# Will this change to a Trainium2 kernel pass its check?

The kernel runs 4 model parts in a row (eva02, gmlpl, whispd, pythia410) on the 8 cores of one Trainium2 chip. It is written with Tile and Bass and kept as a source tree under src/, which a build step joins into one file. The check builds it, runs it in the instruction-level simulator with the race detector on, and compares the outputs with a reference. The source before the change passes.

## The change

~~~diff
--- a/src/eva02/load.py
+++ b/src/eva02/load.py
@@ -25,6 +25,10 @@
     whole("eva02.wo", ins["eva02_w_o"].rearrange("(k p) n -> p k n", p=128))
     for key in ("gate", "up"):
         whole("eva02.w" + key, ins[f"eva02_w_{key}"].rearrange("(p c) n -> p c n", c=CH))
+def later(kit):
+    def whole(name, src):
+        kit.stream.add(name, lambda: [(kit.buf(name)[:], src)])
+    ins = kit.ins
     kit.stream.add("gmlpl.wpos", lambda: [(kit.buf("gmlpl.wpos")[:], ins["gmlpl_w_pos0"].rearrange("(t p) s -> p t s", p=128))])
     src = ins["eva02_w_down"].rearrange("(k p) n -> p k n", p=HP)
     whole("eva02.wslice", src[:, :, bass.ds(kit.pid * 128, 128)])
--- a/src/eva02/plan.py
+++ b/src/eva02/plan.py
@@ -22,8 +22,8 @@
         ("v", (P, KT, P), BF16, "e.qkv", "e.attend"),
         ("wo", (P, CORES, D), BF16, "e.qkv", "e.mix"),
         *((f"w{n}", (P, CH, HT * HP), BF16, "e.qkv", "e.mlp") for n in ("gate", "up")),
-        *((f"wdown#{k}", (HP, 4, D), BF16, "e.qkv", "e.down") for k in range(2 * HT)),
-        ("wslice", (HP, HCH, P), BF16, "e.qkv", "e.mix"),
+        *((f"wdown#{k}", (HP, 4, D), BF16, "e.mix", "e.down") for k in range(2 * HT)),
+        ("wslice", (HP, HCH, P), BF16, "e.mix", "e.mix"),
         ("own12", (2, P), FP32, "e.mix", "e.mlp"),
         ("two12", (2, 2, P), BF16, "e.mix", "e.mlp"),
         ("s1", (OWN, D), FP32, "e.mix", "e.down"),
--- a/src/gmlpl/plan.py
+++ b/src/gmlpl/plan.py
@@ -23,12 +23,12 @@
 def bufs():
     c = LAST["c"]
     one = [
-        ("wu", (P, CH, CHANNELS), BF16, "e.mlp", c),
-        ("wv", (P, CH, CHANNELS), BF16, "e.mlp", c),
+        ("wu", (P, CH, CHANNELS), BF16, "g.in", c),
+        ("wv", (P, CH, CHANNELS), BF16, "g.in", c),
         ("wout", (P, M, D), BF16, "g.in", c),
         ("pick2", (OWN, 2, 96 + 84), BF16, "g.out", c),
         ("pick1", (OWN, 664), BF16, "g.out", c),
-        ("wpos", (P, 4, N), BF16, "e.qkv", "e.mix"),
+        ("wpos", (P, 4, N), BF16, "e.mix", "e.mix"),
         ("wT", (P, len(SOURCES), N), BF16, "e.mix", c),
         ("rs", (33, 2, N), BF16, "g.in", "g.in"),
         ("rsf", (33, N), FP32, "g.in", "g.in"),
--- a/src/pythia410/load.py
+++ b/src/pythia410/load.py
@@ -2,18 +2,19 @@
 def angles(kit):
     tile = kit.buf("pythia410.angle")
     return [(tile[:, i, :], kit.ins["pythia410_" + n][:, :].to_broadcast([B, ROT])) for i, n in enumerate(("cos", "sin"))]
+def cache(kit, n):
+    tile, src = kit.buf(f"pythia410.{n}raw"), kit.ins[f"pythia410_{n}_past"].rearrange("b h s e -> s b h e")
+    return [(tile[:, b : b + 12, 64 * h : 64 * h + 64], src[:, b : b + 12, h, :]) for b in range(0, B, 12) for h in range(2)]
+def keys(kit):
+    kit.stream.add("pythia410.kraw", lambda: cache(kit, "k"))
 def stream(kit):
     add, ins = kit.stream.add, kit.ins
-    def cache(n):
-        tile, src = kit.buf(f"pythia410.{n}raw"), ins[f"pythia410_{n}_past"].rearrange("b h s e -> s b h e")
-        return [(tile[:, b : b + 12, 64 * h : 64 * h + 64], src[:, b : b + 12, h, :]) for b in range(0, B, 12) for h in range(2)]
     def qkv():
         tile = kit.buf("pythia410.wqkv")
         return [(tile[:, :, i, :], ins["pythia410_w_" + n].rearrange("(p c) n -> p c n", c=CH)) for i, n in enumerate("qkv")]
     def whole(name, src):
         add("pythia410." + name, lambda: [(kit.buf("pythia410." + name)[:], src)])
-    add("pythia410.kraw", lambda: cache("k"))
-    add("pythia410.vraw", lambda: cache("v"))
+    add("pythia410.vraw", lambda: cache(kit, "v"))
     add("pythia410.wqkv", qkv)
     whole("wup", ins["pythia410_w_up"].rearrange("(p c) n -> p c n", c=CH))
     whole("wo", ins["pythia410_w_o"][:, :])
--- a/src/pythia410/plan.py
+++ b/src/pythia410/plan.py
@@ -16,10 +16,10 @@
 )
 def bufs():
     one = [
-        ("kraw", (P, B, P), BF16, "w.cross", "p.attend"),
+        ("kraw", (P, B, P), BF16, "e.mlp", "g.out"),
         ("vraw", (P, B, P), BF16, "w.cross", "p.attend"),
-        ("kT", (P, B, PAST + 1), BF16, "w.cross", "p.attend"),
-        ("qd", (P, B, B), BF16, "w.cross", "p.attend"),
+        ("kT", (P, B, PAST + 1), BF16, "e.down", "p.attend"),
+        ("qd", (P, B, B), BF16, "e.down", "p.attend"),
         ("wqkv", (P, CH, 3, P), BF16, "w.cross", "p.attend"),
         ("wo", (P, D), BF16, "w.mlp", "p.out"),
         ("wup", (P, CH, 512), BF16, "w.mlp", "p.out"),
--- a/src/schedule.py
+++ b/src/schedule.py
@@ -68,7 +68,7 @@
     kit.nc.gpsimd.memset(kit.buf("vec.rows")[:], 0.0)
     kit.stream.now(kit.nc.sync, ["vec.rows"], BLOCKS.moves(kit))
     e_load.owned(kit)
-    for load in (e_load.stream, w_load.source, g_load.stream, w_load.stream, p_load.stream):
+    for load in (e_load.stream, w_load.source, e_load.later, p_load.keys, g_load.stream, w_load.stream, p_load.stream):
         load(kit)
 def vectors(kit):
     sp, load = kit.nc.sync, kit.stream.now
@@ -86,37 +86,39 @@
 def eva02(kit, fill, pump, gates):
     kit.ropes = Ring(kit.arena, "eva02.rope", 4)
     enter(kit, "e.qkv")
-    pump("eva02.wup")
+    pump("whispd.wcv")
     vectors(kit)
-    pump("eva02.wdown#3")
     fill.chain(e_qkv.run(kit))
     e_boot.blanks(kit)
     e_plan.COLS.widen(kit)
     fill.add("q", e_qkv.rest_of_q(kit))
     fill.add("turn", w_prep.turn_memory(kit, 6))
     fill.finish("q", "turn")
+    w_prep.send_memory(kit)
     enter(kit, "e.attend")
     BLOCKS.turn(kit, 7)
     fill.chain(e_attend.run(kit))
     enter(kit, "e.mix")
+    fill.add("source", w_prep.source(kit, 6))
+    fill.spend(7.0)
+    fill.chain(e_mix.run(kit, 0, 2, lambda: fill.spend(3.0)), lambda: pump("eva02.wdown#1", gates["e.mix"]))
     g_prep.lower(kit)
-    fill.chain(e_mix.run(kit, 0, 2, lambda: warm.idle(kit, 3.5)))
     fill.chain(e_terms.make(kit, 6))
     fill.chain(g_prep.turn(kit, Banks(kit.arena, 6, 2)))
-    warm.idle(kit, 2.5, 5)
+    warm.idle(kit, 1.5, 5)
     enter(kit, "e.mlp")
-    fill.chain(e_mlp.run(kit, (0, 6)), lambda: pump("gmlpl.wu", gates["e.mlp"]))
-    w_prep.send_memory(kit)
+    fill.chain(e_mlp.run(kit, (0, 6)), lambda: pump("pythia410.kraw", gates["e.mlp"]))
     fill.chain(e_terms.spread(kit, 7))
-    fill.add("source", w_prep.source(kit, 6))
+    fill.add("keys", p_prep.keys(kit, 6))
     enter(kit, "e.down")
     fill.chain(e_down.run(kit, 0, 2))
 def gmlpl(kit, fill, pump, gates):
     gb, gc = g_config.PARTS
     enter(kit, "g.in")
     g_plan.COLS.widen(kit)
+    pump("gmlpl.wout", gates["e.down"])
     fill.chain(g_inproj.gather(kit, Banks(kit.arena, 2, 2), lambda: fill.spend(3.0)))
-    fill.spend(3.5)
+    fill.spend(4.5)
     g_inproj.arrange(kit, gb, "dve")
     fill.chain(g_inproj.side_half(kit, gb, Banks(kit.arena, 0, 2), g_config.SOURCES[:2], 0.0), lambda: pump("whispd.wv", gates["g.in.b"]))
     fill.chain(g_inproj.gate_half(kit, gb, Banks(kit.arena, 2, 2)))
@@ -137,6 +139,7 @@
     fill.add("mask", w_prep.causal(kit, 6))
 def whispd(kit, fill, pump, gates, y0):
     _, gc = g_config.PARTS
+    fill.finish("source", "keys")
     enter(kit, "w.self")
     kit.consts.turned_rows(kit)
     fill.finish("mask")
@@ -144,11 +147,9 @@
     fill.add("gmlp", g_inproj.gate_half(kit, gc, Banks(kit.arena, 6, 2)), g_gate.run(kit, gc, 6, 3.0, False), *others[0], g_out.wait(4.0), *others[1])
     fill.chain(w_self.run(kit))
     pump("whispd.wco2", gates["w.heads.q"])
-    fill.finish("source")
     enter(kit, "w.cross")
     fill.chain(w_cross.run(kit, lambda: kit.wires.gather(y0[:, :, :], kit.buf("eva02.y")[:], "R p f -> S R p f")))
-    pump("pythia410.kraw", gates["w.heads.cq"])
-    fill.add("keys", p_prep.keys(kit, 6))
+    pump("pythia410.vraw", gates["w.heads.cq"])
     results.split_rows(kit, kit.outs[0], y0, [(row, 0, 8, j, n) for row, n, j in e_config.PIECES])
     enter(kit, "w.mlp")
     pump("pythia410.wqkv", gates["w.wco"])
@@ -158,7 +159,7 @@
     for row, at in ((48, 0), (0, 48)):
         kit.nc.sync.dma_start(out=kit.outs[2][row : row + 48, :], in_=y2[at : at + 48, :768])
     p_plan.COLS.widen(kit)
-    fill.finish("gmlp", "keys")
+    fill.finish("gmlp")
 def pythia410(kit, fill, y1):
     enter(kit, "p.attend")
     fill.chain(p_qkv.run(kit))
--- a/src/whispd/plan.py
+++ b/src/whispd/plan.py
@@ -18,14 +18,14 @@
     + [(n, "whispd_" + n, D, as_row) for n in ("b_o", "b_co")],
 )
 def bufs():
-    heads = [("w" + n, (P, CH, TRIO), BF16, "e.mlp" if n in ("ck", "cv") else "g.in", "w.self" if n in ("ck", "cv") else "w.self" if n in "qkv" else "w.cross") for n in ("q", "k", "v", "cq", "ck", "cv")]
+    heads = [("w" + n, (P, CH, TRIO), BF16, "e.qkv" if n in ("ck", "cv") else "g.in", "g.out" if n in ("ck", "cv") else "w.self" if n in "qkv" else "w.cross") for n in ("q", "k", "v", "cq", "ck", "cv")]
     one = heads + [
         ("mem", (96, 2, D), BF16, "boot", "e.attend"),
         ("memT", (P, CH, PART), BF16, "boot", "e.down"),
-        ("wcv2", (P, CH, P), BF16, "e.mlp", "w.self"),
-        ("bcv2", (1, P), BF16, "e.mlp", "w.self"),
-        ("ckT", (P, MEM), BF16, "e.mlp", "w.cross"),
-        ("cv", (P, KT, P), BF16, "e.mlp", "w.cross"),
+        ("wcv2", (P, CH, P), BF16, "e.mix", "w.self"),
+        ("bcv2", (1, P), BF16, "e.mix", "w.self"),
+        ("ckT", (P, MEM), BF16, "e.mix", "w.cross"),
+        ("cv", (P, KT, P), BF16, "e.mix", "w.cross"),
         ("wo", (P, 4, D), BF16, "g.out", "w.cross"),
         ("wo2", (HD, 4, D), BF16, "g.out", "w.cross"),
         ("wco", (P, 4, D), BF16, "w.self", "w.mlp"),
@@ -49,7 +49,7 @@
         ("part", (N, D), BF16, "w.mlp", "w.mlp"),
         ("sum", (N, SLICE), BF16, "w.mlp", "w.mlp"),
     ]
-    one += [("two", (P, 2, CH, PART), BF16, "e.mlp", "w.self")]
+    one += [("two", (P, 2, CH, PART), BF16, "e.mix", "w.self")]
     return [Buf("whispd." + n, *rest) for n, *rest in one] + COLS.plan()
 def landing():
     return [
~~~

## Review

The diff moves whispd source preparation, pythia410 keys and some loads earlier and changes lifetimes in four plan files. The hunks of src/schedule.py set the new order; what do its whole eva02 function and its gmlpl function up to line 129 run, and where does each enter, pump and fill call there stand before the change?

~~~text
$ cat -n src/schedule.py | sed -n '50,129p'
50	        kit.stream = Stream(kit)
51	        kit.fill.idle = lambda us: warm.idle(kit, us)
52	        y0 = tc.nc.dram_tensor("y0_all", [CORES, 80, e_config.D], BF16)
53	        y1 = tc.nc.dram_tensor("y1_all", [416, CORES, g_config.SLICE], BF16)
54	        kit.mem = tc.nc.dram_tensor("mem_all", [CORES, 128, 6, 192], BF16)
55	        dsts = [kit.buf(b.name)[:] for b in landing] + [y0[:, :, :], y1[:, :, :], kit.mem[:, :, :, :]]
56	        kit.wires = stack.enter_context(exchange.opened(tc, dsts, 48))
57	        stack.enter_context(tc.manual_schedule())
58	        begin(kit)
59	        layers(kit, y0, y1)
60	def enter(kit, stage):
61	    kit.arena.now = stage
62	def begin(kit):
63	    kit.consts = consts.Consts(kit)
64	    kit.consts.warm(kit)
65	    warm.idle(kit, 4.5)
66	    e_load.first(kit)
67	    w_load.memory(kit)
68	    kit.nc.gpsimd.memset(kit.buf("vec.rows")[:], 0.0)
69	    kit.stream.now(kit.nc.sync, ["vec.rows"], BLOCKS.moves(kit))
70	    e_load.owned(kit)
71	    for load in (e_load.stream, w_load.source, g_load.stream, w_load.stream, p_load.stream):
72	        load(kit)
73	def vectors(kit):
74	    sp, load = kit.nc.sync, kit.stream.now
75	    load(sp, ["rows"], [*e_plan.ROWS.moves(kit), *g_plan.ROWS.moves(kit), *w_plan.HEAD_ROWS.moves(kit), *w_plan.ROWS.moves(kit), *p_plan.ROWS.moves(kit)])
76	    load(sp, ["gmlpl.cols"], g_plan.COLS.moves(kit))
77	    load(sp, ["whispd.cols"], w_plan.COLS.moves(kit))
78	    load(sp, ["pythia410.cols"], p_plan.COLS.moves(kit))
79	    load(sp, ["pythia410.angle"], p_load.angles(kit))
80	def layers(kit, y0, y1):
81	    fill, pump, gates = kit.fill, kit.stream.pump, kit.gates
82	    eva02(kit, fill, pump, gates)
83	    gmlpl(kit, fill, pump, gates)
84	    whispd(kit, fill, pump, gates, y0)
85	    pythia410(kit, fill, y1)
86	def eva02(kit, fill, pump, gates):
87	    kit.ropes = Ring(kit.arena, "eva02.rope", 4)
88	    enter(kit, "e.qkv")
89	    pump("eva02.wup")
90	    vectors(kit)
91	    pump("eva02.wdown#3")
92	    fill.chain(e_qkv.run(kit))
93	    e_boot.blanks(kit)
94	    e_plan.COLS.widen(kit)
95	    fill.add("q", e_qkv.rest_of_q(kit))
96	    fill.add("turn", w_prep.turn_memory(kit, 6))
97	    fill.finish("q", "turn")
98	    enter(kit, "e.attend")
99	    BLOCKS.turn(kit, 7)
100	    fill.chain(e_attend.run(kit))
101	    enter(kit, "e.mix")
102	    g_prep.lower(kit)
103	    fill.chain(e_mix.run(kit, 0, 2, lambda: warm.idle(kit, 3.5)))
104	    fill.chain(e_terms.make(kit, 6))
105	    fill.chain(g_prep.turn(kit, Banks(kit.arena, 6, 2)))
106	    warm.idle(kit, 2.5, 5)
107	    enter(kit, "e.mlp")
108	    fill.chain(e_mlp.run(kit, (0, 6)), lambda: pump("gmlpl.wu", gates["e.mlp"]))
109	    w_prep.send_memory(kit)
110	    fill.chain(e_terms.spread(kit, 7))
111	    fill.add("source", w_prep.source(kit, 6))
112	    enter(kit, "e.down")
113	    fill.chain(e_down.run(kit, 0, 2))
114	def gmlpl(kit, fill, pump, gates):
115	    gb, gc = g_config.PARTS
116	    enter(kit, "g.in")
117	    g_plan.COLS.widen(kit)
118	    fill.chain(g_inproj.gather(kit, Banks(kit.arena, 2, 2), lambda: fill.spend(3.0)))
119	    fill.spend(3.5)
120	    g_inproj.arrange(kit, gb, "dve")
121	    fill.chain(g_inproj.side_half(kit, gb, Banks(kit.arena, 0, 2), g_config.SOURCES[:2], 0.0), lambda: pump("whispd.wv", gates["g.in.b"]))
122	    fill.chain(g_inproj.gate_half(kit, gb, Banks(kit.arena, 2, 2)))
123	    fill.chain(g_prep.terms(kit, Banks(kit.arena, 6, 2)))
124	    enter(kit, "g.gate")
125	    g_inproj.arrange(kit, gc, "act")
126	    fill.chain(g_gate.run(kit, gb, 0, 0.0, True))
127	    enter(kit, "g.out")
128	    g_prep.picks(kit)
129	    w_plan.COLS.widen(kit)
~~~

The result shows g_prep.lower before e_mix.run and the fill of w_prep.source added inside e.mlp before the change. The reordered pumps and fills rest on Stream, kit.fill, gates and Banks; in which files and lines are their classes and the uses of gates?

~~~text
$ grep -rnE 'class |gates\[|def (pump|chain|spend|finish|source|send_memory|turn_memory|lower|keys|idle|slot)\b|gates =' src
src/gmlpl/config.py:11:class Part:
src/gmlpl/config.py:25:class Out:
src/gmlpl/prep.py:7:def lower(kit):
src/schedule.py:81:    fill, pump, gates = kit.fill, kit.stream.pump, kit.gates
src/schedule.py:108:    fill.chain(e_mlp.run(kit, (0, 6)), lambda: pump("gmlpl.wu", gates["e.mlp"]))
src/schedule.py:121:    fill.chain(g_inproj.side_half(kit, gb, Banks(kit.arena, 0, 2), g_config.SOURCES[:2], 0.0), lambda: pump("whispd.wv", gates["g.in.b"]))
src/schedule.py:130:    pump("whispd.wo2", gates["g.gate.b"])
src/schedule.py:146:    pump("whispd.wco2", gates["w.heads.q"])
src/schedule.py:150:    pump("pythia410.kraw", gates["w.heads.cq"])
src/schedule.py:154:    pump("pythia410.wqkv", gates["w.wco"])
src/schedule.py:156:    pump("pythia410.wdown", gates["w.sum"])
src/common/warm.py:3:def idle(kit, us, bank=7):
src/common/interleave.py:2:class Work(float):
src/common/interleave.py:4:class Wait(float):
src/common/interleave.py:7:class Filler:
src/common/interleave.py:12:class Fillers:
src/common/interleave.py:31:    def spend(self, us):
src/common/interleave.py:42:    def finish(self, *names):
src/common/interleave.py:47:    def chain(self, steps, then=None):
src/common/kit.py:3:class Kit:
src/common/arena.py:6:class Buf:
src/common/arena.py:51:class Arena:
src/common/arena.py:76:class Banks:
src/common/arena.py:83:class Ring:
src/common/stream.py:3:class Stream:
src/common/stream.py:17:    def pump(self, last, gate=None):
src/common/consts.py:17:class Consts:
src/common/vectors.py:3:class Columns:
src/common/vectors.py:26:class Rows:
src/common/vectors.py:46:class Blocks:
src/common/matmul.py:2:def chain(kit, out, pairs, tile_position=None, start=True, stop=True):
src/common/exchange.py:3:class Wires:
src/whispd/common.py:17:def slot(kit, i):
src/whispd/load.py:9:def source(kit):
src/whispd/prep.py:8:def turn_memory(kit, first_bank):
src/whispd/prep.py:17:def send_memory(kit):
src/whispd/prep.py:24:def source(kit, first_bank):
src/whispd/prep.py:37:def keys(kit, banks, g, part):
src/pythia410/prep.py:6:def keys(kit, first_bank):
src/build.py:43:class Module:
(41 lines in all)
~~~

The grep places Buf, Arena, Banks and Ring in src/common/arena.py. Changed lifetimes in the four plan files can change SBUF placement, and two PSUM users in fillers could share banks. How does Arena place a Buf by stages, what does kit.buf check against kit.arena.now, and what orders reuse of a bank?

~~~text
$ cat -n src/common/arena.py | sed -n '5,84p'
5	@dataclass(frozen=True)
6	class Buf:
7	    name: str
8	    shape: tuple
9	    dtype: object
10	    first: str
11	    last: str
12	def place(bufs, stages, limit):
13	    at = {s: i for i, s in enumerate(stages)}
14	    items = []
15	    for b in bufs:
16	        lo, hi = at[b.first], at[b.last]
17	        assert lo <= hi, b
18	        items.append((b.name, bytes_of(b.shape, b.dtype), lo, hi))
19	    assert len({n for n, *_ in items}) == len(items), "two buffers of one name"
20	    keys = (
21	        lambda i: (-i[1] * (1 + i[3] - i[2]), i[0]),
22	        lambda i: (-i[1], i[2], i[0]),
23	        lambda i: (i[2], -i[3], -i[1], i[0]),
24	        lambda i: (-(i[3] - i[2]), -i[1], i[0]),
25	    )
26	    worst = []
27	    for key in keys:
28	        order = sorted(items, key=key)
29	        for _ in range(40):
30	            out, top, late = lowest(order)
31	            if top <= limit:
32	                return out
33	            worst.append((top, late))
34	            order.remove(late)
35	            order.insert(0, late)
36	    raise AssertionError(f"SBUF plan: {min(worst)} for {limit}")
37	def lowest(order):
38	    put, out, top, late = [], {}, 0, None
39	    for item in order:
40	        name, size, lo, hi = item
41	        here = 0
42	        for o, e in sorted((o, o + s) for o, s, l, h in put if l <= hi and lo <= h):
43	            if here + size <= o:
44	                break
45	            here = max(here, e)
46	        put.append((here, size, lo, hi))
47	        out[name] = here
48	        if here + size > top:
49	            top, late = here + size, item
50	    return out, top, late
51	class Arena:
52	    def __init__(self, sbuf, psum, bufs, stages, limit):
53	        self.sbuf, self.psum = sbuf, psum
54	        self.bufs = {b.name: b for b in bufs}
55	        self.offsets = place(bufs, stages, limit)
56	        self.tiles = {}
57	        self.count = 0
58	        self.at = {s: i for i, s in enumerate(stages)}
59	        self.now = stages[0]
60	    def get(self, name):
61	        if name not in self.tiles:
62	            self.tiles[name] = self.fresh(name)
63	        self.check(name)
64	        return self.tiles[name]
65	    def check(self, name):
66	        b = self.bufs[name]
67	        assert self.at[b.first] <= self.at[self.now] <= self.at[b.last], f"{name} lives from {b.first} to {b.last}, not in {self.now}"
68	    def fresh(self, name):
69	        b = self.bufs[name]
70	        self.check(name)
71	        self.count += 1
72	        return self.sbuf.tile(list(b.shape), b.dtype, name=f"{name.replace('.', '_')}_{self.count}", offset=self.offsets[name])
73	    def bank(self, bank, shape, dtype, name):
74	        self.count += 1
75	        return self.psum.tile(list(shape), dtype, name=f"ps_{name}_{self.count}", offset=bank * BANK)
76	class Banks:
77	    def __init__(self, arena, first, turns, width=1):
78	        self.arena, self.first, self.turns, self.width, self.n = arena, first, turns, width, 0
79	    def take(self, shape, dtype, name):
80	        b = self.first + (self.n % self.turns) * self.width
81	        self.n += 1
82	        return self.arena.bank(b, shape, dtype, name)
83	class Ring:
84	    def __init__(self, arena, name, turns):
~~~

The grep places Filler, Fillers, spend, finish and chain in src/common/interleave.py. The diff adds the fills named source and keys earlier than before; it spends 7.0 before e_mix.run and 3.0 as its beside. How does Fillers advance several queues, and can two of them, or a chain and a fill, interleave on bank 6?

~~~text
$ cat -n src/common/interleave.py | sed -n '1,60p'
1	from dataclasses import dataclass, field
2	class Work(float):
3	    pass
4	class Wait(float):
5	    pass
6	@dataclass
7	class Filler:
8	    name: str
9	    steps: object
10	    ready: float = 0.0
11	@dataclass
12	class Fillers:
13	    now: float = 0.0
14	    queue: list = field(default_factory=list)
15	    open: object = None
16	    idle: object = None
17	    def add(self, name, *stages):
18	        self.queue.append(Filler(name, (what for steps in stages for what in steps), self.now))
19	    def step(self):
20	        f = self.open
21	        try:
22	            what = next(f.steps)
23	        except StopIteration:
24	            self.queue.remove(f)
25	            self.open = None
26	            return
27	        if isinstance(what, Wait):
28	            f.ready, self.open = self.now + what, None
29	        else:
30	            self.now += what
31	    def spend(self, us):
32	        end = self.now + us
33	        while self.now < end:
34	            if self.open is None:
35	                self.open = next((f for f in self.queue if f.ready <= self.now), None)
36	            if self.open is None:
37	                until = min([end, *(f.ready for f in self.queue)])
38	                self.idle(until - self.now)
39	                self.now = until
40	                continue
41	            self.step()
42	    def finish(self, *names):
43	        while left := [f for f in self.queue if f.name in names]:
44	            if self.open is None:
45	                self.open = left[0]
46	            self.step()
47	    def chain(self, steps, then=None):
48	        for what in steps:
49	            if isinstance(what, Wait):
50	                self.spend(what)
51	                continue
52	            self.now += what
53	            if then:
54	                then()
55	                then = None
~~~

The function place lets two Bufs share bytes when their stages do not meet, and get asserts the stage; bank makes a new PSUM tile at bank times BANK with no check. Fillers runs one open filler until it yields a Wait or ends, and can leave it unfinished between chains, so bank 6 may be held half-way. Both questions are answered, bar what orders bank reuse. Where does w_prep.source take bank 6, and where does it yield, write two, ckT and cv?

~~~text
$ cat -n src/whispd/prep.py | sed -n '1,75p'
1	from src.common.arena import Banks
2	from src.common.dims import ALU, BF16, FP32, P
3	from src.common.interleave import Wait, Work
4	from src.common.matmul import chain, copy_out
5	from src.whispd import common
6	from src.whispd.config import CH, HD, MASKED, N, PART
7	from src.whispd.plan import HEAD_ROWS
8	def turn_memory(kit, first_bank):
9	    mem, memT = kit.buf("whispd.mem"), kit.buf("whispd.memT")
10	    banks = Banks(kit.arena, first_bank, 2)
11	    for half in range(2):
12	        ps = banks.take([P, CH, 96], BF16, "memT")
13	        for c in range(CH):
14	            kit.nc.tensor.transpose(ps[:, c, :], mem[:, half, c::CH], kit.consts.ident[:96, :96])
15	        copy_out(kit, "act" if half else "dve", memT[:, :, 96 * half : 96 * half + 96], ps[:])
16	        yield Work(0.9)
17	def send_memory(kit):
18	    kit.wires.gather(kit.mem[:, :, :, :], kit.buf("whispd.memT")[:], "R p c m -> S R p c m")
19	def compact(kit):
20	    for i in range(2):
21	        at, to = common.slot(kit, i), slice(HD * i, HD * i + HD)
22	        kit.nc.gpsimd.tensor_copy(kit.buf("whispd.wcv2")[:, :, to], kit.buf("whispd.wcv")[:, :, at])
23	        kit.nc.gpsimd.tensor_copy(kit.buf("whispd.bcv2")[:, to], kit.vecs["whispd.b_cv"][:, at])
24	def source(kit, first_bank):
25	    banks, parts = Banks(kit.arena, first_bank, 2), []
26	    def fetch(g):
27	        parts.append(kit.arena.fresh("whispd.two"))
28	        kit.nc.sync.dma_start(out=parts[g][:], in_=kit.mem[2 * g : 2 * g + 2].rearrange("r p c m -> p r c m"))
29	    compact(kit)
30	    fetch(0)
31	    for g in range(4):
32	        yield Wait(2.0)
33	        yield from keys(kit, banks, g, parts[g])
34	        yield from values(kit, banks, g, parts[g])
35	        if g < 3:
36	            fetch(g + 1)
37	def keys(kit, banks, g, part):
38	    nc, w, bias = kit.nc, kit.buf("whispd.wck"), kit.vecs["whispd.b_ck"]
39	    ps = banks.take([P, 2 * PART], FP32, "ck")
40	    view, ones = ps[:].rearrange("p (r m) -> p r m", r=2), HEAD_ROWS.ones(kit, 1).to_broadcast([1, 2 * PART])
41	    for c in range(CH + 1):
42	        for i in range(2):
43	            at, rows = common.slot(kit, i), slice(HD * i, HD * i + HD)
44	            if c < CH:
45	                nc.tensor.matmul(view[rows], w[:, c, at], part[:, :, c, :], start=c == 0, stop=False, skip_group_check=True)
46	            else:
47	                nc.tensor.matmul(ps[rows, :], bias[:, at], ones, start=False, stop=True, skip_group_check=True)
48	        if c % 2:
49	            yield Work(0.6)
50	    copy_out(kit, "act" if g % 2 else "dve", kit.buf("whispd.ckT")[:, 2 * PART * g : 2 * PART * (g + 1)], ps[:])
51	def values(kit, banks, g, part):
52	    w, cv, bias = (kit.buf("whispd." + n) for n in ("wcv2", "cv", "bcv2"))
53	    ps = banks.take([P, 3, P], FP32, "cv")
54	    for tile, row, r, m, n in ((0, 0, 0, 0, 128), (1, 0, 0, 128, 64), (1, 64, 1, 0, 64), (2, 0, 1, 64, 128)):
55	        own = [(part[:, r, c, m : m + n], w[:, c, :]) for c in range(CH)]
56	        chain(kit, ps[row : row + n, tile, :], own + [(HEAD_ROWS.ones(kit, n), bias[:])])
57	        yield Work(0.7)
58	    copy_out(kit, "dve" if g % 2 else "act", cv[:, 3 * g : 3 * g + 3, :], ps[:])
59	def causal(kit, bank):
60	    nc, mask = kit.nc, kit.buf("whispd.mask")
61	    nc.gpsimd.memset(mask[:], 0.0)
62	    nc.gpsimd.affine_select(out=mask[:], in_=mask[:], pattern=[[-1, N]], compare_op=ALU.is_ge, fill=MASKED, base=0, channel_multiplier=1)
63	    ps = kit.arena.bank(bank, [N, N], BF16, "maskT")
64	    nc.tensor.transpose(ps[:], mask[:], kit.consts.ident[:N, :N])
65	    nc.vector.tensor_copy(kit.buf("whispd.maskT")[:], ps[:])
66	    yield Work(0.3)
~~~

Those lines answer it: keys takes bank 6 and values bank 7, three yields of 0.6 and four of 0.7 come before the copies, and a spend ending between them leaves a tile whose copy is not yet written. Hazards: bank 6 or 7 reused half-way, two overwritten, kit.mem read before the gather, queue blocking, lifetimes. Which steps of src/eva02 yield Work or Wait or take banks?

~~~text
$ grep -rnE '^def |yield|Banks\(|\.bank\(|take\(|wait\(|idle|banks|gates|for .* in range' src/eva02
src/eva02/boot.py:4:def blanks(kit):
src/eva02/boot.py:5:    for t in range(HT):
src/eva02/boot.py:7:def angles(kit):
src/eva02/boot.py:9:    ps = kit.arena.bank(2, [64, 128 * KT], BF16, "angle")
src/eva02/boot.py:10:    for t in range(KT):
src/eva02/boot.py:14:        ps = kit.arena.bank(2 + 2 * i, [128, 1024], FP32, "angle")
src/eva02/boot.py:18:def fold(kit, name, engine):
src/eva02/boot.py:21:    for c in range(CH):
src/eva02/boot.py:26:    ps = kit.arena.bank(6, [1, 128], FP32, "bias")
src/eva02/boot.py:27:    chain(kit, ps[:], ((b[:, c : c + 1], w[:, c, :]) for c in range(CH)))
src/eva02/down.py:7:def run(kit, bank, gram_bank):
src/eva02/down.py:9:    w = [kit.buf(f"eva02.wdown#{i}") for i in range(6)]
src/eva02/down.py:12:    ps, gram = [kit.arena.bank(bank + i, [OWN, 512], FP32, "down") for i in range(2)], kit.arena.bank(gram_bank, [OWN, OWN + 1], FP32, "gram")
src/eva02/down.py:13:    for t in range(HT):
src/eva02/down.py:16:        kit.gate("e.down", chain(kit, gram[:], ((raw[:, r, :OWN], raw[:, r, :]) for r in range(CORES)), start=t == 0, stop=last))
src/eva02/down.py:20:        order = [(i, r) for i in range(2) for r in range(CORES)] if last else [(i, r) for r in range(CORES) for i in range(2)]
src/eva02/down.py:23:        yield Work(4.6)
src/eva02/down.py:26:def statistics(kit, gram, own):
src/eva02/down.py:38:def pre(kit, x1, mv):
src/eva02/mix.py:9:def run(kit, bank, turn_bank, beside):
src/eva02/mix.py:12:    ps, stats = [kit.arena.bank(bank + i, [OWN, 512], FP32, "wo") for i in range(2)], kit.small.tile([OWN, 2, 6], FP32, name="ln_stats")
src/eva02/mix.py:16:    warm.idle(kit, 2.5, bank + 2)
src/eva02/mix.py:18:        kit.gate("e.mix", chain(kit, ps[i][:], ((mixall[:, r, :], wo[:, r, at]) for r in range(CORES)), start=False))
src/eva02/mix.py:19:        yield Work(2.1)
src/eva02/mix.py:26:    norm.feature_major(kit, Banks(kit.arena, turn_bank, 2), n2[:], OWN, CH, lambda c: h2T[:, c, :], kit.vecs["eva02.g_m"], kit.vecs["eva02.b_m"])
src/eva02/mix.py:27:    for i in range(2):
src/eva02/mix.py:29:    yield Work(0.6)
src/eva02/norm.py:6:def stats(kit, i):
src/eva02/norm.py:9:def turn(kit, i, mv, ns, banks):
src/eva02/norm.py:10:    n = ns.take()
src/eva02/norm.py:12:    ps = banks.take([128, CH, 128], BF16, "hT")
src/eva02/norm.py:15:def leave(kit, i, ps, engine):
src/eva02/config.py:11:def place(token):
src/eva02/mlp.py:7:def run(kit, banks):
src/eva02/mlp.py:9:    h2, w = [kit.buf(f"eva02.h2all{i}") for i in range(2)], [kit.buf("eva02.w" + a) for a in ("gate", "up")]
src/eva02/mlp.py:10:    sgs, banks = Ring(kit.arena, "eva02.sg", 3), Banks(kit.arena, *banks)
src/eva02/mlp.py:11:    for t in range(HT):
src/eva02/mlp.py:13:        for g in range(2):
src/eva02/mlp.py:14:            gate, up = (banks.take([HP, N], FP32, name) for name in ("gate", "up"))
src/eva02/mlp.py:15:            for half in range(2):
(105 lines in all)
~~~

The grep shows e_mix.run calls an idle in bank 2, yields Work 2.1 per half, then yields 0.6, and that e_mlp.run takes banks 0 to 5; gmlpl was not covered. With spend 7.0, source likely has group 0 done and waits for ready 8.6 after its start. Where does e_mix.run call beside, which bank runs next, and what is gated?

~~~text
$ cat -n src/eva02/mix.py | sed -n '1,40p'
1	from src.common import norm, warm
2	from src.common.arena import Banks
3	from src.common.dims import CORES, FP32
4	from src.common.interleave import Work
5	from src.common.matmul import chain
6	from src.eva02.config import CH, D, EPS, OWN
7	from src.eva02.plan import ROWS
8	HALVES = (slice(0, 512), slice(512, D))
9	def run(kit, bank, turn_bank, beside):
10	    nc = kit.nc
11	    mixall, wo, xo, x1, n2, h2T = (kit.buf("eva02." + n) for n in ("mixall", "wo", "xo", "x1", "n2", "h2T"))
12	    ps, stats = [kit.arena.bank(bank + i, [OWN, 512], FP32, "wo") for i in range(2)], kit.small.tile([OWN, 2, 6], FP32, name="ln_stats")
13	    for i, at in enumerate(HALVES):
14	        nc.tensor.matmul(ps[i][:], kit.consts.ident[:OWN, :OWN], xo[:, at], start=True, stop=False)
15	        nc.tensor.matmul(ps[i][:], ROWS.ones(kit, OWN), kit.vecs["eva02.b_o"][:, at], start=False, stop=False)
16	    warm.idle(kit, 2.5, bank + 2)
17	    for i, at in enumerate(HALVES):
18	        kit.gate("e.mix", chain(kit, ps[i][:], ((mixall[:, r, :], wo[:, r, at]) for r in range(CORES)), start=False))
19	        yield Work(2.1)
20	    for i, at in enumerate(HALVES):
21	        nc.vector.bn_stats(out=stats[:, i, :], in_=ps[i][:])
22	        nc.scalar.copy(x1[:, at], ps[i][:])
23	    mv = norm.finish_stats(kit, stats[:], OWN, EPS)
24	    norm.apply(kit, n2[:], x1[:], mv, OWN)
25	    beside()
26	    norm.feature_major(kit, Banks(kit.arena, turn_bank, 2), n2[:], OWN, CH, lambda c: h2T[:, c, :], kit.vecs["eva02.g_m"], kit.vecs["eva02.b_m"])
27	    for i in range(2):
28	        kit.wires.gather(kit.buf(f"eva02.h2all{i}")[:], h2T[:, 4 * i : 4 * i + 4, :], "R p c j -> S p R c j")
29	    yield Work(0.6)
~~~

Answer: beside runs at line 25, after both 2.1 yields, then the turn in turn_bank 2; chain gates e.mix. From zero at source's start, spend ends at 7.0, the yields give 11.2, spend 3.0 ends at or past 14.2: 11.2 plus 1.8 plus 0.7 plus 0.7 is 14.4, so values of group 1 likely stays open in bank 7. Does g_prep.turn take bank 7?

~~~text
$ cat -n src/gmlpl/prep.py | sed -n '1,60p'
1	from src.common.arena import Banks
2	from src.common.dims import ALU, BF16, FP32, P
3	from src.common.interleave import Work
4	from src.common.matmul import chain, copy_out
5	from src.gmlpl.config import M, N, SHIFT, SOURCES
6	from src.gmlpl.plan import ROWS
7	def lower(kit):
8	    w = kit.buf("gmlpl.wpos")
9	    for t in range(4):
10	        kit.nc.gpsimd.affine_select(
11	            out=w[:, t, :], in_=w[:, t, :], pattern=[[-1, N]], compare_op=ALU.is_ge, fill=0.0, base=128 * t, channel_multiplier=1
12	        )
13	def first_column(s0):
14	    return 128 * (s0 // 128)
15	def turn(kit, banks):
16	    nc, low, wT = kit.nc, kit.buf("gmlpl.wpos"), kit.buf("gmlpl.wT")
17	    for i, (s0, rows) in enumerate(SOURCES):
18	        ps, c0 = banks.take([P, N], BF16, "wT"), first_column(s0)
19	        for t in range(c0 // 128, 4):
20	            nc.tensor.transpose(ps[:rows, 128 * t : 128 * t + 128], low[:, t, s0 : s0 + rows], kit.consts.ident[:])
21	        copy_out(kit, "dve", wT[:rows, i, c0:], ps[:rows, c0:])
22	        yield Work(0.5)
23	def terms(kit, banks):
24	    nc, wT, rs, rsf, ones = kit.nc, kit.buf("gmlpl.wT"), kit.buf("gmlpl.rs"), kit.buf("gmlpl.rsf"), kit.consts.ones
25	    at = ROWS.row
26	    ps = banks.take([at + 1, N], FP32, "rs")
27	    for i, (s0, rows) in enumerate(SOURCES):
28	        c0 = first_column(s0)
29	        nc.tensor.matmul(ps[at:, c0:], ones[:rows, 0:1], wT[:rows, i, c0:], start=i == 0, stop=True, skip_group_check=True)
30	    yield Work(1.0)
31	    nc.vector.tensor_copy(rs[at:, 0, :], ps[at:])
32	    nc.vector.tensor_tensor(out=rsf[at:], in0=ps[at:], in1=rs[at:, 0, :], op=ALU.subtract)
33	    nc.vector.tensor_copy(rs[at:, 1, :], rsf[at:])
34	    for m in range(M):
35	        ps, b = banks.take([P, N], FP32, "term"), kit.vecs["gmlpl.b_s"][0:1, 128 * m : 128 * m + 128]
36	        chain(kit, ps[:], [(b, rs[at:, 0, :]), (b, rs[at:, 1, :]), (ROWS.ones(kit, P), kit.vecs["gmlpl.b_pos"])])
37	        copy_out(kit, "act", kit.buf("gmlpl.term")[:, m, :], ps[:])
38	        yield Work(0.9)
39	def picks(kit):
40	    nc, two, one = kit.nc, kit.buf("gmlpl.pick2"), kit.buf("gmlpl.pick1")
41	    nc.gpsimd.memset(two[:], 1.0)
42	    nc.gpsimd.memset(one[:], 1.0)
43	    for side, odd in ((0, 1), (1, 0)):
44	        here = two[:, side, :]
45	        nc.gpsimd.affine_select(out=here, in_=here, pattern=[[-2, 180]], compare_op=ALU.is_equal, fill=0.0, base=168 - odd, channel_multiplier=1)
46	        nc.gpsimd.affine_select(out=here, in_=here, pattern=[[0, 180]], compare_op=ALU.is_ge, fill=0.0, base=23, channel_multiplier=-1)
47	    nc.gpsimd.affine_select(out=one[:], in_=one[:], pattern=[[-1, 664]], compare_op=ALU.is_equal, fill=0.0, base=SHIFT - 24, channel_multiplier=1)
48	    nc.gpsimd.affine_select(out=one[:], in_=one[:], pattern=[[0, 664]], compare_op=ALU.is_ge, fill=0.0, base=-24, channel_multiplier=1)
~~~

Answer: g_prep.turn takes banks 6 and 7 in turn, line 18, and yields Work alone, so it runs no source step. Between beside and it stands e_terms.make(kit, 6), not yet read, where a Wait could finish values. Over src, which lines yield Wait or add, finish or spend fillers, and which banks does eva02/terms.py take?

~~~text
$ grep -rnE 'Wait\(|fill\.(add|finish|spend)|e_terms|def (make|spread)|Banks\(kit.arena, bank|arena\.bank\(bank, |SOURCES =' src
src/gmlpl/config.py:9:SOURCES = ((0, 96), (96, 96), (192, 128), (320, 128), (448, 64))
src/gmlpl/inproj.py:25:    yield Wait(arrival)
src/gmlpl/gate.py:10:    yield Wait(wait)
src/gmlpl/gate.py:19:    yield Wait(2.0)
src/gmlpl/out.py:25:    ps = kit.arena.bank(bank, [out.rows, SLICE], FP32, "gsum")
src/gmlpl/out.py:32:    yield Wait(us)
src/schedule.py:18:from src.eva02 import terms as e_terms
src/schedule.py:95:    fill.add("q", e_qkv.rest_of_q(kit))
src/schedule.py:96:    fill.add("turn", w_prep.turn_memory(kit, 6))
src/schedule.py:97:    fill.finish("q", "turn")
src/schedule.py:104:    fill.chain(e_terms.make(kit, 6))
src/schedule.py:110:    fill.chain(e_terms.spread(kit, 7))
src/schedule.py:111:    fill.add("source", w_prep.source(kit, 6))
src/schedule.py:118:    fill.chain(g_inproj.gather(kit, Banks(kit.arena, 2, 2), lambda: fill.spend(3.0)))
src/schedule.py:119:    fill.spend(3.5)
src/schedule.py:131:    fill.add("side", g_inproj.side_half(kit, gc, Banks(kit.arena, 6, 2), g_config.SOURCES[2:], 0.0))
src/schedule.py:133:    fill.spend(2.7)
src/schedule.py:136:    fill.finish("side")
src/schedule.py:137:    fill.add("mask", w_prep.causal(kit, 6))
src/schedule.py:142:    fill.finish("mask")
src/schedule.py:144:    fill.add("gmlp", g_inproj.gate_half(kit, gc, Banks(kit.arena, 6, 2)), g_gate.run(kit, gc, 6, 3.0, False), *others[0], g_out.wait(4.0), *others[1])
src/schedule.py:147:    fill.finish("source")
src/schedule.py:151:    fill.add("keys", p_prep.keys(kit, 6))
src/schedule.py:161:    fill.finish("gmlp", "keys")
src/common/warm.py:6:        ps = kit.arena.bank(bank, [128, 512], FP32, "warm")
src/common/interleave.py:4:class Wait(float):
src/common/vectors.py:65:        ps = kit.arena.bank(bank, [128, self.n], BF16, "vec")
src/whispd/common.py:14:    yield Wait(2.2)
src/whispd/common.py:21:    ps = kit.arena.bank(bank, [P, N], FP32, "heads")
src/whispd/common.py:38:    yield Wait(2.7)
src/whispd/cross_attn.py:21:        yield Wait(1.5)
src/whispd/mlp.py:25:    yield Wait(2.7)
src/whispd/self_attn.py:12:    yield Wait(2.7)
src/whispd/self_attn.py:24:    yield Wait(0.8)
src/whispd/prep.py:32:        yield Wait(2.0)
src/whispd/prep.py:63:    ps = kit.arena.bank(bank, [N, N], BF16, "maskT")
src/pythia410/qkv.py:11:    yield Wait(2.5)
src/pythia410/out.py:29:    yield Wait(2.5)
src/eva02/terms.py:7:def make(kit, bank):
src/eva02/terms.py:13:    ps = kit.arena.bank(bank, [2, P], FP32, "s12")
(42 lines in all)
~~~

Answer: 40 of 42 lines appear; e_terms.make takes bank 6 at line 13 of src/eva02/terms.py, and no eva02 line among them yields Wait. So g_prep.turn's second tile likely enters bank 7 with values of group 1 uncopied. In the Tile library, where is the rule for a new tile over an older one at a fixed offset, and for later use of the older one?

~~~text
$ grep -rnE '[Oo]verlap.*(tile|release|offset)|[Dd]eadlock|manual_schedule|after.*released|released tile|offset: *(int|Optional)' lib/concourse
(library or docs, not printed)
~~~

The grep points to tile_rust.pyi, offset at line 128 and manual_schedule at 667, and to tile_scheduler.py lines 119 to 191, on the scheduler's deadlocks. The rule itself was not shown. Do the lines around offset 128 say when a tile's slot is freed and what a later instruction on the older tile does?

~~~text
$ cat -n lib/concourse/tile_rust.pyi | sed -n '108,187p'
(library or docs, not printed)
~~~

Answer: those lines declare the offset argument and do not say when a tile's slot is freed. Between group 1's second values matmul chain and its copy stand e_terms.make and g_prep.turn; two matches stayed hidden, so a Wait inside terms.py stays open. What does docs say on tiles at a fixed offset, on slot release, and on later use of an older tile whose bytes a newer one takes?

~~~text
$ grep -rnE 'offset=|[Ss]ame (bytes|offset|slot|bank)|slot.*(release|wait|free)|(release|freed|reuse).*(tile|slot)|[Dd]eadlock|stale' docs
(library or docs, not printed)
~~~

Answer: docs/trainium-docs/programming-models/02-tile.md line 48 says that among tiles placed with offset=, the first write of one waits for the last use of those that were written before it at overlapping bytes, line 246 that a tile's release depends on all its accessors, and line 206, on the order written under manual_schedule, that the compile stops with a deadlock when the slot that one instruction wants can be freed only by another that comes later in the order of the same engine. The bank 7 hazard therefore likely deadlocks. Placement, pump gates, kit.mem order and queue order remain open. Does the check stop in the build?

## Verdict

1. The change starts w_prep.source in e.mix, with spend(7.0), then spend(3.0) as beside of e_mix.run. Before, schedule.py:111 added it after g_prep.turn (line 105), so the two could not meet in banks 6 and 7.
2. Whispd prep.py:31-34 gives Wait 2.0, three yields of 0.6 (bank 6) and four of 0.7 (bank 7). From zero, group 0 ends at 2.0+1.8+2.8=6.6; the next Wait makes group 1 ready at 8.6, and spend stops at 7.0.
3. mix.py:19 adds 2.1 twice: 11.2. beside (line 25) runs to 14.2: 11.2+1.8+0.7+0.7=14.4. Group 1's cv tile stays open in bank 7, two of four matmul chains and its copy unwritten (prep.py:54-58).
4. mix.py:29 and gmlpl prep.py:22 yield Work, which advances no filler. gmlpl prep.py:18-20 puts its second wT tile in bank 7.
5. The first transpose into that tile waits for cv's release, which needs its copy; the copy needs matmuls that stand later on the same tensor engine under manual_schedule (schedule.py:57). Nothing guards this, since no finish("source") comes before line 105: likely a cycle of waits.
6. Bank 6 is closed for e_terms.make: ck's copy (prep.py:50) precedes values. A Wait hidden in terms.py stays open.
7. Open: SBUF placement, pump gates and queue order, the kit.mem gather against its reads, and wpos against lower. They weigh less.

Forecast: deadlock.

## The check

~~~text
tile_stack_eva02_gmlpl_whispd_pythia410.py: 50 modules, 1959 lines
E   concourse.bass_interp.DeadlockException: Deadlock detected!
E   Tile ps_wT_203_1242 (needed by I-1243, InstMatmult from src/gmlpl/prep.py:20) is waiting for a slot of tag 'offset=14336 bytes=2048 bufs=1 align_bytes=32' of pool 'banks' (bufs=1); all of that tag's slots are held by ps_cv_195_1162.
E   If the tiles on a line above must be live at the same time, raise bufs= for their tag or give some of them another tag.
E   If tiles on the same bytes must be live at the same time, give one of them other bytes, for example with offset= or a larger ring window.
Core 0 deadlocked waiting for tile slot ps_wT_203_1242 (space=PSUM, bytes=262144, tag=Some("offset=14336 bytes=2048 bufs=1 align_bytes=32_banks_98")) in I-1243
(cores stuck: [0]; every core's waits and its program are in check.log)
1 failed
~~~

## Finding the cause

The message names ps_wT_203_1242 waiting on ps_cv_195_1162 at offset 14336, the bank 7 cycle of the trace. A cure should leave no uncopied filler tile where a later user takes bank 6 or 7 either, and p_prep.keys now shares the queue with source. Which banks does pythia410 keys take, and can it wait?

~~~text
$ cat -n src/pythia410/prep.py | sed -n '1,40p'
1	from src.common.arena import Banks
2	from src.common.dims import BF16, P
3	from src.common.interleave import Work
4	from src.common.matmul import copy_out
5	from src.pythia410.config import B, PAST
6	def keys(kit, first_bank):
7	    kit.nc.gpsimd.memset(kit.buf("pythia410.qd")[:], 0.0)
8	    raw, kT = kit.buf("pythia410.kraw"), kit.buf("pythia410.kT")
9	    banks = Banks(kit.arena, first_bank, 2)
10	    for b in range(0, B, 8):
11	        ps = banks.take([P, 8, P], BF16, "kT")
12	        for i in range(8):
13	            kit.nc.tensor.transpose(ps[:, i, :], raw[:, b + i, :], kit.consts.ident[:])
14	        copy_out(kit, "act" if b % 16 else "dve", kT[:, b : b + 8, 0:PAST], ps[:])
15	        yield Work(0.9)
~~~

Answer: keys takes banks 6 and 7 in turn, copies each tile out before its 0.9 yield, and has no Wait, so stopping there holds no bank. Group 2 of source would next run in the first two spends of gmlpl. Where does g_inproj.gather call its beside, and which Work, Wait and banks stand between those spends and g_prep.terms?

~~~text
$ cat -n src/gmlpl/inproj.py | sed -n '8,65p'
8	    src, n, hT = kit.buf("eva02.y")[:64, :D], kit.buf("gmlpl.n"), kit.buf("gmlpl.hT")
9	    for part in PARTS:
10	        kit.nc.gpsimd.memset(kit.buf(f"gmlpl.stats.{part.name}")[:], 0.0)
11	    mv = norm.row_stats(kit, src, OWN, D, EPS)
12	    norm.apply(kit, n[:], src, mv, OWN)
13	    beside()
14	    norm.feature_major(kit, turn_banks, n[:], OWN, CH, lambda c: hT[:, c, :], kit.vecs["gmlpl.g_a"], kit.vecs["gmlpl.b_a"])
15	    kit.wires.gather(kit.buf("gmlpl.land")[:], hT[:].rearrange("p c j -> p (c j)"), "R p f -> S p R f")
16	    yield Work(0.5)
17	def arrange(kit, part, engine):
18	    land = kit.buf("gmlpl.land")[:].rearrange("p r (c j) -> p c r j", c=CH)[:, :, :, part.row : part.row + part.own]
19	    for c in range(0, CH, 3):
20	        copy_out(kit, engine, kit.buf(f"gmlpl.hall.{part.name}")[:, c : c + 3], land[:, c : c + 3])
21	def side_half(kit, part, banks, sources, arrival):
22	    nc, x = kit.nc, part.name
23	    hall, vg, stats, wv = *(kit.buf(f"gmlpl.{n}.{x}") for n in ("hall", "vg", "stats")), kit.buf("gmlpl.wv")
24	    flat = hall[:].rearrange("p c r j -> p c (r j)")
25	    yield Wait(arrival)
26	    for i, (s0, rows) in enumerate(sources):
27	        ps, at = banks.take([rows, CHANNELS], FP32, "v"), s0 - part.t0
28	        first = chain(kit, ps[:], [(ROWS.ones(kit, rows), kit.vecs["gmlpl.b_v"])] + [(flat[:, c, at : at + rows], wv[:, c, :]) for c in range(CH)])
29	        kit.gate(f"g.in.{x}", first)
30	        nc.scalar.activation(vg[:rows, i, :], ps[:], ACT.Gelu_apprx_tanh)
31	        nc.vector.bn_stats(out=stats[:rows, i, :], in_=vg[:rows, i, :])
32	        yield Work(1.9)
33	    kit.wires.gather(kit.buf(f"gmlpl.statall.{x}")[:], stats[:].rearrange("p i k -> p (i k)"), "R p f -> S p R f")
34	def gate_half(kit, part, banks):
35	    nc, x, n = kit.nc, part.name, part.n
36	    hall, wu, ug = kit.buf(f"gmlpl.hall.{x}"), kit.buf("gmlpl.wu"), kit.buf(f"gmlpl.ug.{x}")
37	    for m in range(M):
38	        ps = banks.take([P, n], FP32, "u")
39	        chain(kit, ps[:], ((wu[:, c, 128 * m : 128 * m + 128], hall[:, c].rearrange("p r j -> p (r j)")) for c in range(CH)))
40	        nc.scalar.activation(ug[:, m, :], ps[:], ACT.Gelu_apprx_tanh, bias=kit.vecs["gmlpl.b_u"][:, m : m + 1])
41	        yield Work(CH * n / 1400)
~~~

The changed src/schedule.py now holds the spends in e.mix and gmlpl and the later pumps. The later hunks of gmlpl and the start of whispd were not printed in whole before. After g_prep.terms, which fillers are added, spent or finished, and what stands on banks 6 and 7 before finish of source and keys?

~~~text
$ cat -n src/schedule.py | sed -n '98,165p'
98	    enter(kit, "e.attend")
99	    BLOCKS.turn(kit, 7)
100	    fill.chain(e_attend.run(kit))
101	    enter(kit, "e.mix")
102	    fill.add("source", w_prep.source(kit, 6))
103	    fill.spend(7.0)
104	    fill.chain(e_mix.run(kit, 0, 2, lambda: fill.spend(3.0)), lambda: pump("eva02.wdown#1", gates["e.mix"]))
105	    g_prep.lower(kit)
106	    fill.chain(e_terms.make(kit, 6))
107	    fill.chain(g_prep.turn(kit, Banks(kit.arena, 6, 2)))
108	    warm.idle(kit, 1.5, 5)
109	    enter(kit, "e.mlp")
110	    fill.chain(e_mlp.run(kit, (0, 6)), lambda: pump("pythia410.kraw", gates["e.mlp"]))
111	    fill.chain(e_terms.spread(kit, 7))
112	    fill.add("keys", p_prep.keys(kit, 6))
113	    enter(kit, "e.down")
114	    fill.chain(e_down.run(kit, 0, 2))
115	def gmlpl(kit, fill, pump, gates):
116	    gb, gc = g_config.PARTS
117	    enter(kit, "g.in")
118	    g_plan.COLS.widen(kit)
119	    pump("gmlpl.wout", gates["e.down"])
120	    fill.chain(g_inproj.gather(kit, Banks(kit.arena, 2, 2), lambda: fill.spend(3.0)))
121	    fill.spend(4.5)
122	    g_inproj.arrange(kit, gb, "dve")
123	    fill.chain(g_inproj.side_half(kit, gb, Banks(kit.arena, 0, 2), g_config.SOURCES[:2], 0.0), lambda: pump("whispd.wv", gates["g.in.b"]))
124	    fill.chain(g_inproj.gate_half(kit, gb, Banks(kit.arena, 2, 2)))
125	    fill.chain(g_prep.terms(kit, Banks(kit.arena, 6, 2)))
126	    enter(kit, "g.gate")
127	    g_inproj.arrange(kit, gc, "act")
128	    fill.chain(g_gate.run(kit, gb, 0, 0.0, True))
129	    enter(kit, "g.out")
130	    g_prep.picks(kit)
131	    w_plan.COLS.widen(kit)
132	    pump("whispd.wo2", gates["g.gate.b"])
133	    fill.add("side", g_inproj.side_half(kit, gc, Banks(kit.arena, 6, 2), g_config.SOURCES[2:], 0.0))
134	    fill.chain(g_out.send(kit, g_config.ODD, 0))
135	    fill.spend(2.7)
136	    fill.chain(g_out.add(kit, g_config.ODD, 2))
137	    kit.wires.gather(kit.buf("whispd.x")[:].rearrange("p (r f) -> p r f", f=g_config.SLICE), kit.buf("gmlpl.sum.odd")[:], "R p f -> S p R f")
138	    fill.finish("side")
139	    fill.add("mask", w_prep.causal(kit, 6))
140	def whispd(kit, fill, pump, gates, y0):
141	    _, gc = g_config.PARTS
142	    fill.finish("source", "keys")
143	    enter(kit, "w.self")
144	    kit.consts.turned_rows(kit)
145	    fill.finish("mask")
146	    others = [g_out.send(kit, o, 6) for o in g_config.OTHERS], [g_out.add(kit, o, 6 + i % 2) for i, o in enumerate(g_config.OTHERS)]
147	    fill.add("gmlp", g_inproj.gate_half(kit, gc, Banks(kit.arena, 6, 2)), g_gate.run(kit, gc, 6, 3.0, False), *others[0], g_out.wait(4.0), *others[1])
148	    fill.chain(w_self.run(kit))
149	    pump("whispd.wco2", gates["w.heads.q"])
150	    enter(kit, "w.cross")
151	    fill.chain(w_cross.run(kit, lambda: kit.wires.gather(y0[:, :, :], kit.buf("eva02.y")[:], "R p f -> S R p f")))
152	    pump("pythia410.vraw", gates["w.heads.cq"])
153	    results.split_rows(kit, kit.outs[0], y0, [(row, 0, 8, j, n) for row, n, j in e_config.PIECES])
154	    enter(kit, "w.mlp")
155	    pump("pythia410.wqkv", gates["w.wco"])
156	    fill.chain(w_mlp.run(kit))
157	    pump("pythia410.wdown", gates["w.sum"])
158	    y2 = kit.buf("whispd.y")
159	    for row, at in ((48, 0), (0, 48)):
160	        kit.nc.sync.dma_start(out=kit.outs[2][row : row + 48, :], in_=y2[at : at + 48, :768])
161	    p_plan.COLS.widen(kit)
162	    fill.finish("gmlp")
163	def pythia410(kit, fill, y1):
164	    enter(kit, "p.attend")
165	    fill.chain(p_qkv.run(kit))
~~~

Answer: gather calls beside at line 13 and uses banks 2 and 3; g_prep.terms takes banks 6 and 7 at line 125. With group 1 closed in e.mix, spend 3.0 and spend 4.5 run group 2 (4.6), then keys, which stops with no bank held. finish at line 142 takes whatever of source and keys is then left. Does the kernel with a longer beside spend pass?

The build stops because ps_wT_203_1242 needs bank 7 (offset 14336), held by ps_cv_195_1162. src/schedule.py:103 spends 7.0: Wait 2.0, then 1.8 and 2.8 for group 0 of w_prep.source, then a new Wait. e_mix.run yields 2.1 twice, reaching 11.2. The changed line 104 spends 3.0, to 14.2; group 1 takes 1.8, 0.7 and 0.7, reaching 14.4, so values stops with two matmul chains and the copy at src/whispd/prep.py:58 unwritten. g_prep.turn at line 107 then takes bank 7 for its second wT tile, while the matmuls that must precede the copy come later on the tensor engine. Group 1 needs 4.6 in all, and the beside spend on line 104 gives it 3.0.

~~~diff
--- a/src/schedule.py
+++ b/src/schedule.py
@@ -101,7 +101,7 @@
     enter(kit, "e.mix")
     fill.add("source", w_prep.source(kit, 6))
     fill.spend(7.0)
-    fill.chain(e_mix.run(kit, 0, 2, lambda: fill.spend(3.0)), lambda: pump("eva02.wdown#1", gates["e.mix"]))
+    fill.chain(e_mix.run(kit, 0, 2, lambda: fill.spend(5.0)), lambda: pump("eva02.wdown#1", gates["e.mix"]))
     g_prep.lower(kit)
     fill.chain(e_terms.make(kit, 6))
     fill.chain(g_prep.turn(kit, Banks(kit.arena, 6, 2)))
~~~

The longer spend ends at 16.2, after group 1 closes at 15.8 and yields its Wait, so bank 7 should be free for g_prep.turn and this deadlock should go. The kernel likely passes; SBUF lifetimes and load order were not wholly read.

~~~text
tile_stack_eva02_gmlpl_whispd_pythia410.py: 50 modules, 1959 lines
Relative error of output 0 in the simulator: 4.868e-03
Relative error of output 1 in the simulator: 6.221e-03
Relative error of output 2 in the simulator: 7.761e-03
Relative error of output 3 in the simulator: 8.249e-03
1 passed
~~~

## Why

The change starts w_prep.source in e.mix. In src/schedule.py, spend(7.0) completes group 0, and the beside spend(3.0) stops group 1 inside values, after two of its four matmul chains and before the copy at src/whispd/prep.py:58. Its cv tile still holds bank 7 when g_prep.turn puts its second wT tile there, and the missing chains stand after that tile's transposes on the tensor engine. The build stopped with a deadlock: ps_wT_203_1242 waited for a slot held by ps_cv_195_1162. Changing only 3.0 to 5.0 lets group 1 reach its copy and next Wait, and that run passed. In these runs g_prep.turn failed with source paused before the copy of its tile in bank 7, and held with source not yet added, as before the change, or paused at its Wait, as in the passing version.

Read before the verdict: src/schedule.py:50-129, src/common/arena.py:5-84, src/common/interleave.py:1-60, src/whispd/prep.py:1-75, src/eva02/mix.py:1-40, src/gmlpl/prep.py:1-60, lib/concourse/tile_rust.pyi:108-187.
